# Will this change to a Trainium2 kernel pass its check?

The kernel runs 3 model parts in a row (pythia1b, helium, granmoe) on the 8 cores of one Trainium2 chip. It is written with Tile and Bass and kept as a source tree under src/, which a build step joins into one file. The check builds it, runs it in the instruction-level simulator with the race detector on, and compares the outputs with a reference. The source before the change passes.

## The change

~~~diff
--- a/src/pythia1b/plan.py
+++ b/src/pythia1b/plan.py
@@ -36,5 +36,5 @@
         self.y = [a("late", 6144 + 3072 * j, f"y{j}", [P, 8, HALF], BF, (0, 9)) for j in range(2)]
         self.own = [[a("small", 6144 + 768 * (1 - h) + 384 * j, f"own{h}{j}", [P, HALF], BF, (5, 10)) for j in range(2)] for h in range(2)]
         self.rows = [a("small", 8448 + 1024 * (1 - h), f"rows{h}", [Q, 2, 256], BF, (6, 10)) for h in range(2)]
-        self.all_rows = [a("early", 32768, "all_rows0", [Q, 2, 2048], BF, (9, 10)), k.nc.dram_tensor("y0_rows1", [Q, 2, 2048], BF)]
+        self.all_rows = [a("early", 32768, "all_rows0", [Q, 2, 2048], BF, (9, 10)), a("early", 40960, "all_rows1", [Q, 2, 2048], BF, (9, 10))]
 
--- a/src/schedule.py
+++ b/src/schedule.py
@@ -15,8 +15,8 @@
     k = Kernel(tc, ins, outs)
     setup.place(k)
     k.py, k.he, k.gr = PythiaPlan(k), HeliumPlan(k), GranmoePlan(k)
-    targets = [*k.py.recv[LATE], *k.py.recv[EARLY], *k.py.y, k.he.last_recv, k.gr.recv, k.he.all_rows, k.py.all_rows[EARLY]]
-    drams = [k.he.recv_dram[:, :, :, :], k.py.all_rows[LATE][:, :, :]]
+    targets = [*k.py.recv[LATE], *k.py.recv[EARLY], *k.py.y, k.he.last_recv, k.gr.recv, k.he.all_rows, *k.py.all_rows]
+    drams = [k.he.recv_dram[:, :, :, :]]
     with tc.manual_schedule():
         k.x = Exchange(k, [t[:] for t in targets] + drams, 14)
         first_rows(k)
@@ -43,6 +43,7 @@
     p = k.py
     with Section(k) as s:
         k.stream.run(s, helium_load.gate_up(k, 0))
+        k.stream.run(s, helium_load.gate_up(k, 1))
         scores.emit(k, s)
         up.tiles(k, s, LATE, (0, 1))
         mix.turn(k, s, LATE)
@@ -73,11 +74,9 @@
         up.tiles(k, s, EARLY, (3, 4, 5, 6, 7))
         rows.turn(k, s, p.own[LATE], p.rows[LATE])
 def helium(k):
-    p = k.py
     with Section(k) as s:
         gains = helium_norm.gains(k, s)
         wait(k.nc.sync, gains[8])
-        k.stream.run(s, helium_load.gate_up(k, 1))
         gate.emit(k, s, gains, helium_norm.squares(k, s), range(4))
     with Section(k) as s:
         gate.emit(k, s, None, None, range(4, 7))
@@ -87,8 +86,6 @@
         k.stream.run(s, granmoe_load.projections(k))
         k.stream.run(s, granmoe_load.cache(k, "v"))
         k.stream.run(s, granmoe_load.output(k))
-    k.x.gather_rows(p.all_rows[LATE][:, :, :], p.rows[LATE][:])
-    rows.store(k, k.nc.sync, p.all_rows[LATE], k.outs[0], 192)
     with Section(k) as s:
         helium_down.tiles(k, s, range(8))
     k.x.send(k.he.last_recv[:], k.he.last[:], repeat="R p d t -> S p R d t")
@@ -98,34 +95,36 @@
     k.x.send(k.he.recv_dram[:, :, :, :], k.he.part[:], rearrange="R p (S a) t -> S p R a t")
 def granmoe(k):
     p = k.py
+    k.x.gather_rows(p.all_rows[LATE][:], p.rows[LATE][:])
     with Section(k) as s:
         down.tiles(k, s, EARLY, EVEN)
     k.x.scatter_parts(p.recv[EARLY][0][:], p.part[EARLY][0][:])
     with Section(k) as s:
+        mark = k.stream.load(s, k.he.recv, k.he.recv[:], k.he.recv_dram[:, :, :, :])
+        s.frees(mark, k.he.recv_dram)
         keys.pairs(k, s, range(12))
-        down.tiles(k, s, EARLY, ODD[:2])
+        down.tiles(k, s, EARLY, ODD[:3])
         h, squared = granmoe_norm.rows(k, s)
-        down.tiles(k, s, EARLY, ODD[2:3])
+        down.tiles(k, s, EARLY, ODD[3:4])
         root = granmoe_norm.root(k, s, squared)
         there = granmoe_project.emit(k, s, h, root)
-        down.tiles(k, s, EARLY, ODD[3:4])
+        down.tiles(k, s, EARLY, ODD[4:5])
         new = granmoe_project.turn(k, s, there)
-        down.tiles(k, s, EARLY, ODD[4:5])
+        down.tiles(k, s, EARLY, ODD[5:6])
         there = granmoe_scores.emit(k, s)
-        down.tiles(k, s, EARLY, ODD[5:7])
-        there = granmoe_mix.turn(k, s, there)
-        down.tiles(k, s, EARLY, ODD[7:8])
+        down.tiles(k, s, EARLY, ODD[6:8])
     k.x.scatter_parts(p.recv[EARLY][1][:], p.part[EARLY][1][:])
     with Section(k) as s:
-        mark = k.stream.load(s, k.he.recv, k.he.recv[:], k.he.recv_dram[:, :, :, :])
-        s.frees(mark, k.he.recv_dram)
+        there = granmoe_mix.turn(k, s, there)
+        marks = [helium_fold.tile(k, s, 0)]
+        there = granmoe_mix.values(k, s, there, new)
+        marks.append(helium_fold.tile(k, s, 1))
+        output.project(k, s, there)
+    k.x.send(k.gr.recv[:], k.gr.part[:], repeat="R p n -> S p R n")
     with Section(k) as s:
-        there = granmoe_mix.values(k, s, there, new)
-        marks = [helium_fold.tile(k, s, j) for j in range(2)]
-        output.project(k, s, there)
         rows.turn(k, s, k.he.own, k.he.rows, *marks)
-    k.x.send(k.gr.recv[:], k.gr.part[:], repeat="R p n -> S p R n")
     k.x.gather_rows(k.he.all_rows[:], k.he.rows[:])
+    rows.store(k, k.nc.sync, p.all_rows[LATE], k.outs[0], 192)
 def ends(k):
     p = k.py
     with Section(k) as s:
~~~

## Review

The change moves all_rows1 from a DRAM tensor into SBUF at early 40960, moves helium gate_up(k, 1) earlier, and reorders the granmoe sections. What do the first 80 lines of the unchanged schedule order, and where do the sections and collectives stand?

~~~text
$ cat -n src/schedule.py | sed -n '1,80p'
1	from src.common import rows, setup
2	from src.common.exchange import Exchange
3	from src.common.kernel import Kernel
4	from src.common.order import Section, wait
5	from src.granmoe import keys, load as granmoe_load, mix as granmoe_mix, norm as granmoe_norm, output, project as granmoe_project
6	from src.granmoe import rotation, scores as granmoe_scores
7	from src.granmoe.plan import Plan as GranmoePlan
8	from src.helium import down as helium_down, fold as helium_fold, gate, load as helium_load, norm as helium_norm
9	from src.helium.plan import Plan as HeliumPlan
10	from src.pythia1b import down, fold, load, mix, norm, project, scores, tables, up
11	from src.pythia1b.config import EARLY, LATE
12	from src.pythia1b.plan import Plan as PythiaPlan
13	EVEN, ODD = range(0, 16, 2), range(1, 16, 2)
14	def run(tc, ins, outs):
15	    k = Kernel(tc, ins, outs)
16	    setup.place(k)
17	    k.py, k.he, k.gr = PythiaPlan(k), HeliumPlan(k), GranmoePlan(k)
18	    targets = [*k.py.recv[LATE], *k.py.recv[EARLY], *k.py.y, k.he.last_recv, k.gr.recv, k.he.all_rows, k.py.all_rows[EARLY]]
19	    drams = [k.he.recv_dram[:, :, :, :], k.py.all_rows[LATE][:, :, :]]
20	    with tc.manual_schedule():
21	        k.x = Exchange(k, [t[:] for t in targets] + drams, 14)
22	        first_rows(k)
23	        attention_and_late_rows(k)
24	        late_exchange(k)
25	        helium(k)
26	        granmoe(k)
27	        ends(k)
28	        k.x.close()
29	    k.arena.close()
30	def first_rows(k):
31	    weights = load.weights(k)
32	    setup.early(k)
33	    with Section(k) as s:
34	        load.rows(k, s)
35	        k.stream.batch(s, k.small[0], k.vectors[0].loads(), k.nc.scalar)
36	        k.stream.batch(s, k.small[1], k.vectors[1].loads() + load.angles(k) + granmoe_load.angles(k), k.nc.sync)
37	        k.stream.run(s, weights)
38	        norm.emit(k, s)
39	    load.residual(k)
40	    project.emit(k)
41	    rotation.emit(k)
42	def attention_and_late_rows(k):
43	    p = k.py
44	    with Section(k) as s:
45	        k.stream.run(s, helium_load.gate_up(k, 0))
46	        scores.emit(k, s)
47	        up.tiles(k, s, LATE, (0, 1))
48	        mix.turn(k, s, LATE)
49	        up.tiles(k, s, LATE, (2,))
50	        mix.values(k, s, LATE)
51	        up.tiles(k, s, LATE, (3,))
52	        mix.turn(k, s, EARLY)
53	        up.tiles(k, s, LATE, (4,))
54	        mix.values(k, s, EARLY)
55	        up.tiles(k, s, LATE, (5, 6, 7))
56	        s.frees(k.mark["scores"], p.q, p.k)
57	    with Section(k) as s:
58	        tables.residual(k, s)
59	    for j, which in enumerate((EVEN, ODD)):
60	        with Section(k) as s:
61	            down.tiles(k, s, LATE, which)
62	        k.x.scatter_parts(p.recv[LATE][j][:], p.part[LATE][j][:])
63	def late_exchange(k):
64	    p = k.py
65	    with Section(k) as s:
66	        up.tiles(k, s, EARLY, (0, 1, 2))
67	        fold.tile(k, s, LATE, 0)
68	    k.x.gather_tiles(p.y[0][:], p.own[LATE][0][:])
69	    with Section(k) as s:
70	        fold.tile(k, s, LATE, 1)
71	    k.x.gather_tiles(p.y[1][:], p.own[LATE][1][:])
72	    with Section(k) as s:
73	        up.tiles(k, s, EARLY, (3, 4, 5, 6, 7))
74	        rows.turn(k, s, p.own[LATE], p.rows[LATE])
75	def helium(k):
76	    p = k.py
77	    with Section(k) as s:
78	        gains = helium_norm.gains(k, s)
79	        wait(k.nc.sync, gains[8])
80	        k.stream.run(s, helium_load.gate_up(k, 1))
~~~

Pythia's plan puts all_rows0 at early 32768 with interval 9 to 10, and the change adds early 40960. What does the Helium plan hold in early, with which intervals?

~~~text
$ cat -n src/helium/plan.py | sed -n '1,60p'
1	from src.common.names import BF, F32, P
2	from src.helium.config import FF, K, PARTS, ROWS
3	class Plan:
4	    def __init__(self, k):
5	        a = k.arena.place
6	        self.w_gate = [a("early", at, f"w_gate{i}", [P, K, PARTS[i][1]], BF, (3, 7)) for i, at in enumerate((0, 32768))]
7	        self.w_up = [a("early", at, f"h_w_up{i}", [P, K, PARTS[i][1]], BF, (3, 7)) for i, at in enumerate((16384, 44544))]
8	        self.w_down = [a("mlp", 8192 * (1 + i), f"h_w_down{i}", [P, 2, 2048], BF, (7, 8)) for i in range(3)]
9	        self.w_down.append(a("mlp", 32768, "h_w_down3", [P, 1, 2048], BF, (7, 8)))
10	        self.g = [a("early", 56320 + 768 * i, f"g{i}", [P, ROWS], F32, (7, 7)) for i in range(2)]
11	        self.u = [a("early", 57856 + 768 * i, f"u{i}", [P, ROWS], F32, (7, 7)) for i in range(2)]
12	        self.root = a("early", 59392, "root", [P, ROWS], F32, (7, 7))
13	        self.sq = [a("hm", 9216 + 1536 * i, f"sq{i}", [P, 4, ROWS], BF, (7, 7)) for i in range(2)]
14	        self.h = [a("part", 6144 + 3072 * j, f"h{j}", [P, 8, ROWS], BF, (7, 7)) for j in range(2)]
15	        self.hid = [a("hid", 384 * f, f"h_hid{f}", [P, ROWS], BF, (7, 8)) for f in range(len(FF))]
16	        self.part = a("part", 6144, "h_part", [P, 16, ROWS], BF, (8, 9))
17	        self.recv = a("early", 8192, "h_recv", [P, 8, 2, ROWS], BF, (9, 10))
18	        self.recv_dram = k.nc.dram_tensor("h_recv_dram", [P, 8, 2, ROWS], BF)
19	        self.last = a("small", 11520, "last_part", [P, 8, 24], BF, (8, 9))
20	        self.last_recv = a("small", 0, "last_recv", [P, 8, 8, 24], BF, (0, 9))
21	        self.own = [a("small", 7680 + 384 * j, f"h_own{j}", [P, ROWS], BF, (9, 10)) for j in range(2)]
22	        self.rows = a("small", 10496, "h_rows", [96, 2, 256], BF, (9, 10))
23	        self.all_rows = a("early", 24576, "h_all_rows", [96, 2, 2048], BF, (9, 10))
~~~

w_gate1 at early 32768 and h_w_up1 at 44544 lie where all_rows1 goes, ending at phase 7. What does the arena do with the phases, and does anything follow them at run time?

~~~text
$ cat -n src/common/arena.py | sed -n '1,60p'
1	from concourse import mybir
2	from src.common.names import BF, F32
3	REGIONS = {
4	    "const": 2816,
5	    "late": 12288,
6	    "small": 12288,
7	    "mlp": 73728,
8	    "early": 61440,
9	    "hm": 12288,
10	    "att": 14592,
11	    "hid": 6144,
12	    "part": 12288,
13	    "tail": 4864,
14	}
15	class Arena:
16	    def __init__(self, nc):
17	        self.nc = nc
18	        self.base, at = (nc.sbuf_base + 31) // 32 * 32, 0
19	        self.guard = nc.sbuf_tensor("arena", [128, sum(REGIONS.values())], mybir.dt.uint8)
20	        self.guard.__enter__()
21	        self.start = {}
22	        for name, size in REGIONS.items():
23	            self.start[name] = at
24	            at += size
25	        self.placed = []
26	    def close(self):
27	        self.guard.__exit__(None, None, None)
28	    def place(self, region, at, name, shape, dtype, phases):
29	        size = {BF: 2, F32: 4}[dtype]
30	        for n in shape[1:]:
31	            size *= n
32	        assert at % 32 == 0 and at + size <= REGIONS[region], (name, at, size, REGIONS[region])
33	        lo = self.start[region] + at
34	        for other, a, b, life in self.placed:
35	            if lo < b and a < lo + size:
36	                assert phases[0] > life[1] or life[0] > phases[1], f"{name} {phases} meets {other} {life}"
37	        self.placed.append((name, lo, lo + size, phases))
38	        return self.nc.alloc_sbuf_tensor_at(name, shape, dtype, offset=self.base + lo)
~~~

The schedule imports Section and wait from order.py. What does a section order on entry and exit, and what does frees register?

~~~text
$ cat -n src/common/order.py | sed -n '1,70p'
1	class Count:
2	    def __init__(self, tc, name):
3	        self.name, self.sem = name, tc.alloc_semaphore(name)
4	        self.n = 0
5	        self.entry = 0
6	        self.seen = {}
7	    def up(self, inst, after=None, by=1):
8	        if after is not None and after[1] > after[0].entry:
9	            inst.wait_op(after[0].sem, after[1] - after[0].entry, "sem-ge")
10	        inst.then_inc(self.sem, by)
11	        self.n += by
12	        return self, self.n
13	def wait(engine, *marks):
14	    for mark in marks:
15	        if mark is None:
16	            continue
17	        count, value = mark
18	        if value > count.entry and value > count.seen.get(engine, 0):
19	            engine.wait_ge(count.sem, value - count.entry)
20	            count.seen[engine] = value
21	class Section:
22	    def __init__(self, k):
23	        self.k, self.done, self.last, self.constants = k, {}, {}, {}
24	    def __enter__(self):
25	        for count in self.k.counts:
26	            count.entry = count.n
27	            count.seen = {}
28	        self.guard = self.k.tc.tile_critical(done=self.done)
29	        self.guard.__enter__()
30	        self.banks = {}
31	        self.k.section = self
32	        return self
33	    def frees(self, mark, *tensors):
34	        count, value = mark
35	        assert value > count.entry, "a mark from before this section"
36	        for t in tensors:
37	            before = self.last.get((t.name, count.name))
38	            self.last[t.name, count.name] = (count, max(value, before[1] if before else 0), t)
39	    def __exit__(self, *exc):
40	        if exc[0] is None:
41	            for bank in self.banks.values():
42	                if bank.free is not None and bank.free[1] > bank.free[0].entry:
43	                    self.frees(bank.free, bank.tensor)
44	            for count, value, t in self.last.values():
45	                self.done.setdefault((count.sem, value - count.entry), []).append(t[:])
46	            for count in self.k.counts:
47	                if count.n > count.entry:
48	                    self.done.setdefault((count.sem, count.n - count.entry), [])
49	            if self.done:
50	                self.done[next(iter(self.done))].extend(t[:] for t in self.constants.values())
51	            self.k.section = None
52	        return self.guard.__exit__(*exc)
~~~

A section hands tile_critical its marks in done and resets count.entry; the arena compares declared phases where tensors share bytes. What does the exchange do with its targets, the number 14 and each collective?

~~~text
$ cat -n src/common/exchange.py | sed -n '1,40p'
1	ALL = [list(range(8))]
2	class Exchange:
3	    def __init__(self, k, targets, slots):
4	        self.k = k
5	        self.guard = k.tc.collective(replica_groups=ALL, shared_outs=targets, sems=slots)
6	        self.cc = self.guard.__enter__()
7	        self.slot = 0
8	    def close(self):
9	        self.guard.__exit__(None, None, None)
10	    def send(self, dst, src, **pattern):
11	        sem = self.cc.sems[self.slot]
12	        self.slot += 1
13	        inc = self.cc.remote_dma_broadcast_einops(dst, src, remote_sem=sem, **pattern)
14	        self.cc.wait_inc(sem, inc, acquire=[dst])
15	    def scatter_parts(self, dst, src):
16	        self.send(dst, src, rearrange="R p S t -> S p R t")
17	    def gather_tiles(self, dst, src):
18	        self.send(dst, src, repeat="R p t -> S p R t")
19	    def gather_rows(self, dst, src):
20	        self.send(dst, src, repeat="R p t f -> S p t (R f)")
~~~

Exchange.send at lines 10 to 14 writes peers' memory and names only dst in acquire. Hazard one: peers may write all_rows1 over live helium weights. Where does the library define the send and wait_inc?

~~~text
$ grep -rnE 'def remote_dma_broadcast_einops|def wait_inc|def collective|shared_outs' lib/concourse
(library or docs, not printed)
~~~

The grep pointed to tile.py, wait_inc at 727. On which engine does wait_inc run, and does it block that engine before the next send?

~~~text
$ cat -n lib/concourse/tile.py | sed -n '700,778p'
(library or docs, not printed)
~~~

By its docstring in tile.py, wait_inc on a semaphore that is not a kept one, without block_collective, executes no instruction itself; with block_collective=True, Pool waits and this collective's later sends stay behind. Hazard two: mix.turn now takes marks from a closed section, where wait skips values at or below entry. What do granmoe's turn and values wait for, and which tiles do they free?

~~~text
$ cat -n src/granmoe/mix.py | sed -n '1,60p'
1	from src.common import evacuate, transpose
2	from src.common.names import P
3	from src.common.order import wait
4	from src.granmoe.config import PAIRS, ROWS
5	TILES = [(0, 128), (1, 128), (2, 65)]
6	def turn(k, s, there):
7	    nc, p = k.nc, k.gr
8	    bank = k.banks.next(s)
9	    pairs = [(bank.b[0:n, 48 * j:48 * j + 48], p.p[:, P * j:P * j + n]) for j, n in TILES]
10	    done = transpose.into(k, bank, pairs, 48, there)
11	    evacuate.copy(k, nc.vector, bank, done, p.pt[:, 0:2, :], bank.b[:, 0:96])
12	    there = evacuate.copy(k, nc.vector, bank, done, p.pt[0:65, 2, :], bank.b[0:65, 96:144])
13	    s.frees(done, p.p)
14	    s.frees(there, p.pt)
15	    return there
16	def values(k, s, there, new):
17	    nc, p = k.nc, k.gr
18	    bank = k.banks.next(s)
19	    wait(nc.tensor, bank.free, there, new)
20	    for i in range(PAIRS):
21	        for j, n in TILES:
22	            v = p.v[j][0:n, 2 * i:2 * i + 2, :].rearrange("p b e -> p (b e)")
23	            inst = nc.tensor.matmul(bank.f[:, 4 * i:4 * i + 4], lhsT=v, rhs=p.pt[0:n, j, 4 * i:4 * i + 4], start=j == 0, stop=j == 2)
24	    done = k.pe.up(inst)
25	    wait(nc.vector, done, k.mark["mix0"])
26	    for d in range(2):
27	        r = slice(64 * d, 64 * d + 64)
28	        src = bank.f[r, 0:48].rearrange("p (i d g) -> p g i d", d=2, g=2)[:, :, :, d]
29	        there = k.dve.up(nc.vector.tensor_copy(out=p.mix[r].rearrange("p g (i d) -> p g i d", d=2)[:, :, :, d], in_=src))
30	    bank.free = there
31	    s.frees(done, p.pt, *p.v)
32	    s.frees(there, p.mix)
33	    return there
~~~

The mark that turn receives comes from granmoe_scores.emit, which now closes one section earlier. Which tiles does emit write and free, and with which mark?

~~~text
$ cat -n src/granmoe/scores.py | sed -n '1,60p'
1	from src.common import matmul, softmax
2	from src.granmoe.config import KEYS, PAIRS
3	def emit(k, s, *marks):
4	    p = k.gr
5	    bank = k.banks.next(s)
6	    out = bank.f[0:48, 0:KEYS]
7	    done = matmul.group(k, bank, out, [(p.qb[:, 48 * i:48 * i + 48], p.kt[:, i, :]) for i in range(PAIRS)], *marks)
8	    there = softmax.rows(k, bank, done, out, p.p[:], p.soft)
9	    s.frees(done, p.qb, p.kt)
10	    s.frees(there, p.p, p.soft)
11	    return there
~~~

p.p is freed by scores line 10, so its section lists it in done; a wait on the old mark in mix.turn's section is skipped (order.py line 18). Helium's gate reads w_gate1 and w_up1, the bytes under all_rows1. Which engine reads them, in which tiles, and which mark frees them?

~~~text
$ cat -n src/helium/gate.py | sed -n '1,60p'
1	from src.common.names import ACT, ALU, P
2	from src.common.order import wait
3	from src.helium.config import FF, K, ROWS
4	def half(k, s, bank, w, f, at, marks=None):
5	    nc, p, n = k.nc, k.he, FF[f]
6	    wait(nc.tensor, bank.free)
7	    order = [2 * r + j for j in range(2) for r in range(8)]
8	    for i, c in enumerate(order):
9	        wait(nc.tensor, marks and marks[i])
10	        inst = nc.tensor.matmul(bank.f[0:n, at:at + ROWS], lhsT=w[f // 4][:, c, f % 4 * P:f % 4 * P + n], rhs=p.h[c % 2][:, c // 2, :], start=i == 0, stop=i == K - 1)
11	    return k.pe.up(inst)
12	def finish(k, s, bank, f, up, root):
13	    nc, p, n = k.nc, k.he, FF[f]
14	    g, u = p.g[f % 2], p.u[f % 2]
15	    wait(nc.vector, up, root, k.mark.get(("g", f % 2)))
16	    a = k.dve.up(nc.vector.tensor_tensor(out=g[0:n], in0=bank.f[0:n, 0:ROWS], in1=p.root[0:n], op=ALU.mult))
17	    wait(nc.scalar, a)
18	    b = k.act.up(nc.scalar.activation(out=g[0:n], in_=g[0:n], func=ACT.Silu))
19	    bank.free = k.dve.up(nc.vector.tensor_tensor(out=u[0:n], in0=bank.f[0:n, ROWS:2 * ROWS], in1=p.root[0:n], op=ALU.mult))
20	    wait(nc.vector, b, bank.free)
21	    there = k.dve.up(nc.vector.tensor_tensor(out=p.hid[f][0:n], in0=g[0:n], in1=u[0:n], op=ALU.mult))
22	    k.mark["g", f % 2] = there
23	    s.frees(there, p.hid[f], g, u, p.root)
24	    s.frees(b, g)
25	def emit(k, s, gains, squares, which):
26	    p = k.he
27	    for f in which:
28	        bank = k.banks.next(s)
29	        half(k, s, bank, p.w_gate, f, 0, gains if f == 0 else None)
30	        if f == 0:
31	            next(squares), next(squares)
32	        up = half(k, s, bank, p.w_up, f, ROWS)
33	        if f == 0:
34	            next(squares), next(squares)
35	            k.mark["root"] = next(squares)
36	        finish(k, s, bank, f, up, k.mark["root"])
37	    s.frees(up, p.w_gate[f // 4], p.w_up[f // 4], *p.h)
~~~

Gate's PE reads w_gate and w_up (lines 4 to 11) and frees them at line 37. The chain from a core's gate to the sends of he.last and he.part decides when a peer is known to be past the gate. Which tiles does helium_down read and write, and on which engines?

~~~text
$ cat -n src/helium/down.py | sed -n '1,50p'
1	from src.common import evacuate, matmul
2	from src.common.names import P
3	from src.helium.config import FF, LAST, ROWS
4	def tile(k, s, d):
5	    nc, p = k.nc, k.he
6	    bank = k.banks.next(s)
7	    pairs = [(p.w_down[f // 2][0:n, f % 2, d * P:(d + 1) * P], p.hid[f][0:n]) for f, n in enumerate(FF)]
8	    done = matmul.group(k, bank, bank.f[:, 0:ROWS], pairs)
9	    if d < 8:
10	        first = evacuate.copy(k, nc.scalar, bank, done, p.last[:, d, :], bank.f[:, LAST])
11	        s.frees(first, p.last)
12	        there = evacuate.copy(k, nc.vector, bank, first, p.part[:, d, :], bank.f[:, 0:ROWS])
13	    else:
14	        there = evacuate.copy(k, nc.scalar if d % 2 else nc.vector, bank, done, p.part[:, d, :], bank.f[:, 0:ROWS])
15	    s.frees(there, p.part)
16	    return done
17	def tiles(k, s, which):
18	    p = k.he
19	    for d in which:
20	        done = tile(k, s, d)
21	    s.frees(done, *p.w_down, *p.hid)
~~~

Pool work between the sends is one thing that could order peers. Which lines of src put work on gpsimd or pass block_collective?

~~~text
$ grep -rnE 'gpsimd|block_collective|k\.pool|p\.last_recv|recv_dram|k\.he\.recv|last_recv|p\.recv\[|p\.recv\b' src
src/schedule.py:18:    targets = [*k.py.recv[LATE], *k.py.recv[EARLY], *k.py.y, k.he.last_recv, k.gr.recv, k.he.all_rows, k.py.all_rows[EARLY]]
src/schedule.py:19:    drams = [k.he.recv_dram[:, :, :, :], k.py.all_rows[LATE][:, :, :]]
src/schedule.py:62:        k.x.scatter_parts(p.recv[LATE][j][:], p.part[LATE][j][:])
src/schedule.py:94:    k.x.send(k.he.last_recv[:], k.he.last[:], repeat="R p d t -> S p R d t")
src/schedule.py:98:    k.x.send(k.he.recv_dram[:, :, :, :], k.he.part[:], rearrange="R p (S a) t -> S p R a t")
src/schedule.py:103:    k.x.scatter_parts(p.recv[EARLY][0][:], p.part[EARLY][0][:])
src/schedule.py:118:    k.x.scatter_parts(p.recv[EARLY][1][:], p.part[EARLY][1][:])
src/schedule.py:120:        mark = k.stream.load(s, k.he.recv, k.he.recv[:], k.he.recv_dram[:, :, :, :])
src/schedule.py:121:        s.frees(mark, k.he.recv_dram)
src/common/constants.py:3:    nc.gpsimd.memset(t, 1.0)
src/common/constants.py:5:    nc.gpsimd.affine_select(out=t, in_=t, pattern=[[-1, n]], compare_op=ALU.is_equal, fill=0.0, base=0, channel_multiplier=1)
src/common/constants.py:7:    nc.gpsimd.memset(t, 0.0)
src/common/constants.py:8:    nc.gpsimd.affine_select(out=t, in_=t, pattern=[[-1, 2 * rows]], compare_op=ALU.is_ge, fill=-1e30, base=0, channel_multiplier=1)
src/common/constants.py:10:    nc.gpsimd.memset(t, 0.0)
src/common/constants.py:12:    nc.gpsimd.affine_select(out=t, in_=t, pattern=[[-1, n]], compare_op=ALU.not_equal, fill=-1.0, base=-half, channel_multiplier=1)
src/common/constants.py:13:    nc.gpsimd.affine_select(out=t, in_=t, pattern=[[-1, n]], compare_op=ALU.not_equal, fill=1.0, base=half, channel_multiplier=1)
src/pythia1b/fold.py:6:    recv, out = p.recv[half][j], p.own[half][j]
src/pythia1b/load.py:12:    src = k.ins["pythia1b_x"][:, bass.ds(k.nc.gpsimd.partition_id() * 256, 256)]
src/pythia1b/load.py:13:    k.nc.gpsimd.dma_start(out=k.py.xc[:], in_=src.rearrange("(t p) n -> p t n", p=P))
src/granmoe/norm.py:12:        nc.tensor.matmul(out, lhsT=k.use(k.ident)[:], rhs=he.last_recv[:, r, :, :], start=r == 0, stop=False, skip_group_check=True)
src/granmoe/norm.py:22:    s.frees(done, he.last_recv, *k.py.y)
src/granmoe/output.py:22:    done = fold.parts(k, bank, bank.f[:, 0:K * ROWS], [p.recv[:, r, :] for r in range(8)])
src/granmoe/output.py:26:    s.frees(done, p.recv)
src/granmoe/rotation.py:5:    nc.gpsimd.memset(p.sel[:], 0.0)
src/granmoe/rotation.py:6:    nc.gpsimd.memset(p.swp[:], 0.0)
src/granmoe/rotation.py:11:                nc.gpsimd.affine_select(out=out, in_=out, pattern=[[-1, hi - lo]], compare_op=ALU.not_equal, fill=fill, base=base - 64 * g, channel_multiplier=1)
src/granmoe/keys.py:18:    s.frees(k.pool.up(k.nc.gpsimd.memset(t[64:128], 0.0)), t)
src/helium/plan.py:18:        self.recv_dram = k.nc.dram_tensor("h_recv_dram", [P, 8, 2, ROWS], BF)
src/helium/plan.py:20:        self.last_recv = a("small", 0, "last_recv", [P, 8, 8, 24], BF, (0, 9))
src/helium/fold.py:8:    done = fold.parts(k, bank, bank.f[:, 0:ROWS], [p.recv[:, r, j, :] for r in range(8)])
src/helium/fold.py:10:    s.frees(done, p.recv)
~~~

The listing shows no block_collective, and gpsimd in constants, rotation, pythia1b/load.py and keys.py. The detector's cross-core rule was not shown. What does the run show for peers' writes into all_rows1 against gate's reads of helium weights?

## Verdict

1. all_rows1 moves from DRAM to early 40960 to 49152 (2 x 2048 x 2 = 8192 bytes). It lies on w_gate1 (from 32768) and h_w_up1 (from 44544), helium/plan.py lines 6 and 7. Phases (9, 10) and (3, 7) satisfy the arena, which orders nothing at run time.
2. On one core, the core's own gate probably precedes its send.
3. gather_rows also writes seven peers. Its source, rows[LATE], is made in late_exchange, before any helium gate. The sends of he.last and he.part ahead of it need local tiles. exchange.py line 14 makes a wait_inc that does not block.
4. A peer's gate (gate.py line 10) may therefore still read the weights, or its loads may still write them, with no order against the landing. Formerly the target was DRAM. he.all_rows likely has a safe chain, since its source needs parts sent after each gate.
5. mix.turn takes p.p across a section; scores.py line 10 frees it, so its section lists it in done (order.py lines 44 and 45): closed. helium_fold is open; banks are open.
6. The remote write weighs most: data race.

Forecast: data race.

## The check

~~~text
tile_stack_pythia1b_helium_granmoe.py: 48 modules, 1287 lines
E   concourse.bass_interp.WorkerRaceCondition: Worker process crashed during simulation: 1 (exit code 1), 2 (exit code 1), 3 (exit code 1), 4 (exit code 1), 5 (exit code 1), 6 (exit code 1), 7 (exit code 1), 8 (exit code 1)
E   Worker 1 raised bass_rust.RaceCondition: Multi-core race on timed_kernel/all_rows1_176: prior op issued by core 0, current op issued by core 6 (detected on core 0)
E   WRITE(timed_kernel/all_rows1_176) without proper synchronization with prior op READ(timed_kernel/w_gate1_178) which is core 0 PE instruction #833, but this WRITE is only synchronized with core 0 PE instructions through #589.
E   Prior Instruction I-1730 :  PE Matmult out=[dt.float32@bank2_set:[[512, 128], [1, 192]]] in=[dt.bfloat16@timed_kernel/h1_193_set+1344:[[1536, 128], [1, 192]], dt.bfloat16@timed_kernel/w_gate1_178_set+5520:[[5888, 128], [1, 128]]] start_tensor_calc=False stop_tensor_calc=True tile_size=(128, 128) tile_position=(0, 0)  update:S[pe]++1 layer=timed_kernel
E   Current Instruction I-2074 :  PL RemoteDMABroadcastHostgenTriggerAnt wait:S[DMAHOSTGEN3_88]>=16 out=[dt.bfloat16@timed_kernel/all_rows1_176_set:[[4096, 96], [1, 4096]]] in=[dt.bfloat16@timed_kernel/rows1_174_set:[[512, 96], [1, 512]]] contiguous_bytes=512 remote_sem=124 remote_sem_name=collective_6_88 local_sem_update=SyncUpdate(sync_type='semaphore', id=145, ant_name='DMAHOSTGEN3_88', update_mode='sem-add-imm', update_value=16, update_reg=None) src_stride_d=0 src_stride_i=262144 src_stride_j=512 dst_stride_s=512 dst_stride_i=262144 dst_stride_j=4096 dim_i=96 dim_j=2 dst_shared=False cce=0 cce_dtype=0 replica_group_size=8 port_peer_only=False  layer=timed_kernel
E   Prior READ AP: PhysicalAccessPattern(ap=[[5888, 128], [1, 128]], offset=5520, dtype=dt.bfloat16, dynamic_ap_info=None, memref='timed_kernel/w_gate1_178', memsetref='timed_kernel/w_gate1_178_set', shape_register=None, bass_ap=None)
E   Current WRITE AP: PhysicalAccessPattern(ap=[[4096, 96], [2048, 2], [1, 256]], offset=1536, dtype=dt.bfloat16, dynamic_ap_info=None, memref='timed_kernel/all_rows1_176', memsetref='timed_kernel/all_rows1_176_set', shape_register=None, bass_ap=None)
E   Shadow view of prior READ:1176
E   Shadow view of current WRITE:1402
E   Prior Instruction Traceback:
E     File "test_sim_stack_pythia1b_helium_granmoe.py", line 1161, in test_tile_stack_pythia1b_helium_granmoe
E       _rtest()
E     File "test_sim_stack_pythia1b_helium_granmoe.py", line 867, in test_tile_stack_pythia1b_helium_granmoe
E       _ret = tile_stack_pythia1b_helium_granmoe_kernel(tc, ins, outs)
E     File "src/main.py:15, in tile_stack_pythia1b_helium_granmoe_kernel
E       schedule__run(tc, ins, outs)
E     File "src/schedule.py:25, in schedule__run
E       schedule__helium(k)
E     File "src/schedule.py:82, in schedule__helium
E       helium_gate__emit(k, s, None, None, range(4, 7))
E     File "src/helium/gate.py:29, in helium_gate__emit
E       helium_gate__half(k, s, bank, p.w_gate, f, 0, gains if f == 0 else None)
E     File "src/helium/gate.py:10, in helium_gate__half
E       inst = nc.tensor.matmul(bank.f[0:n, at:at + helium_config__ROWS], lhsT=w[f // 4][:, c, f % 4 * common_names__P:f % 4 * common_names__P + n], rhs=p.h[c % 2][:, c // 2, :], start=i == 0, stop=i == helium_config__K - 1)
E   Current Instruction Traceback:
E     File "test_sim_stack_pythia1b_helium_granmoe.py", line 1161, in test_tile_stack_pythia1b_helium_granmoe
E       _rtest()
E     File "test_sim_stack_pythia1b_helium_granmoe.py", line 867, in test_tile_stack_pythia1b_helium_granmoe
E       _ret = tile_stack_pythia1b_helium_granmoe_kernel(tc, ins, outs)
E     File "src/main.py:15, in tile_stack_pythia1b_helium_granmoe_kernel
E       schedule__run(tc, ins, outs)
E     File "src/schedule.py:26, in schedule__run
E       schedule__granmoe(k)
E     File "src/schedule.py:98, in schedule__granmoe
E       k.x.gather_rows(p.all_rows[pythia1b_config__LATE][:], p.rows[pythia1b_config__LATE][:])
E     File "src/common/exchange.py:20, in gather_rows
E       self.send(dst, src, repeat="R p t f -> S p t (R f)")
E     File "src/common/exchange.py:13, in send
E       inc = self.cc.remote_dma_broadcast_einops(dst, src, remote_sem=sem, **pattern)
E     File "concourse/tile.py", line 989, in remote_dma_broadcast_einops
E     File "concourse/bass.py", line 830, in remote_dma_broadcast_einops
E   (The other workers' errors are in this exception's `raised`, and on stderr.)
1 failed
~~~

## Finding the cause

The check named a peer's all_rows1 write against core 0's PE read of w_gate1 at gate.py line 10. A later place for the send may carry the missing order. In norm.py, which engine reads last_recv and what follows it?

~~~text
$ cat -n src/granmoe/norm.py | sed -n '1,40p'
1	from src.common import fold, rms, setup
2	from src.common.names import ACT, ALU
3	from src.common.order import wait
4	from src.granmoe.config import EPS, K, ROWS
5	from src.helium.config import LAST
6	def rows(k, s):
7	    nc, p, he = k.nc, k.gr, k.he
8	    bank = k.banks.next(s)
9	    wait(nc.tensor, bank.free)
10	    out = bank.f[:, 0:K * ROWS]
11	    for r in range(8):
12	        nc.tensor.matmul(out, lhsT=k.use(k.ident)[:], rhs=he.last_recv[:, r, :, :], start=r == 0, stop=False, skip_group_check=True)
13	    for j in range(2):
14	        inst = nc.tensor.matmul(out.rearrange("p (r j t) -> p r j t", r=4, j=2)[:, :, j, :], lhsT=k.ident[:], rhs=k.py.y[j][:, 0:4, LAST], start=False, stop=j == 1, skip_group_check=True)
15	    done = k.pe.up(inst)
16	    wait(nc.vector, done)
17	    bank.free = there = k.dve.up(nc.vector.tensor_copy(out=p.y1[:], in_=out))
18	    wait(nc.scalar, there)
19	    squared = k.act.up(nc.scalar.activation(out=p.sq[:], in_=p.y1[:], func=ACT.Square))
20	    gain = setup.columns(k, "granmoe_g_a", K).unsqueeze(2).to_broadcast([128, K, ROWS])
21	    h = k.dve.up(nc.vector.tensor_tensor(out=p.h[:], in0=p.y1[:], in1=gain, op=ALU.mult), after=there)
22	    s.frees(done, he.last_recv, *k.py.y)
23	    s.frees(h, p.y1, p.h)
24	    s.frees(squared, p.y1)
25	    return h, squared
26	def root(k, s, squared):
27	    p = k.gr
28	    bank = k.banks.next(s)
29	    summed = rms.add_squares(k, bank.f[:, 0:ROWS], [p.sq[:, c, :] for c in range(K)], True, True, bank.free, squared)
30	    there = rms.inverse_root(k, bank, summed, bank.f[:, 0:ROWS], p.root[:], 128 * K, k.use(k.eps)[:, 0:1])
31	    s.frees(summed, p.sq)
32	    s.frees(there, p.root)
33	    return there
~~~

The message shows core 6's send synchronized with core 0's PE only through instruction 589. Which engines make the part that scatter_parts sends, and which mark frees it in pythia1b's down?

~~~text
$ cat -n src/pythia1b/down.py | sed -n '1,40p'
1	from src.common import evacuate, matmul
2	from src.common.names import P
3	from src.pythia1b.config import FF_TILES, HALF, HEAD_TILES
4	def tile(k, s, half, d):
5	    nc, p = k.nc, k.py
6	    bank = k.banks.next(s)
7	    cols = slice(d * P, (d + 1) * P)
8	    pairs = [(p.w_o[:, m, cols], p.mix[half][:, m, :]) for m in range(HEAD_TILES)]
9	    pairs += [(p.w_down[f // 2][:, f % 2, cols], p.hid[half][f][:]) for f in range(FF_TILES)]
10	    done = matmul.group(k, bank, bank.f[:, 0:HALF], pairs)
11	    engine = nc.scalar if d // 2 % 2 else nc.vector
12	    there = evacuate.copy(k, engine, bank, done, p.part[half][d % 2][:, d // 2, :], bank.f[:, 0:HALF])
13	    s.frees(there, p.part[half][d % 2])
14	    return done
15	def tiles(k, s, half, which):
16	    p = k.py
17	    for d in which:
18	        done = tile(k, s, half, d)
19	    s.frees(done, p.w_o, *p.w_down, p.mix[half], *p.hid[half])
~~~

The traceback puts the send at schedule.py line 98 of the changed file. What stands around it now, and after which send would its order be carried by a peer's arrival?

~~~text
$ cat -n src/schedule.py | sed -n '74,141p'
74	        up.tiles(k, s, EARLY, (3, 4, 5, 6, 7))
75	        rows.turn(k, s, p.own[LATE], p.rows[LATE])
76	def helium(k):
77	    with Section(k) as s:
78	        gains = helium_norm.gains(k, s)
79	        wait(k.nc.sync, gains[8])
80	        gate.emit(k, s, gains, helium_norm.squares(k, s), range(4))
81	    with Section(k) as s:
82	        gate.emit(k, s, None, None, range(4, 7))
83	        keys.pad(k, s)
84	        k.stream.run(s, helium_load.down(k))
85	        k.stream.run(s, granmoe_load.cache(k, "k"))
86	        k.stream.run(s, granmoe_load.projections(k))
87	        k.stream.run(s, granmoe_load.cache(k, "v"))
88	        k.stream.run(s, granmoe_load.output(k))
89	    with Section(k) as s:
90	        helium_down.tiles(k, s, range(8))
91	    k.x.send(k.he.last_recv[:], k.he.last[:], repeat="R p d t -> S p R d t")
92	    with Section(k) as s:
93	        helium_down.tiles(k, s, range(8, 16))
94	        output.zeros(k, s)
95	    k.x.send(k.he.recv_dram[:, :, :, :], k.he.part[:], rearrange="R p (S a) t -> S p R a t")
96	def granmoe(k):
97	    p = k.py
98	    k.x.gather_rows(p.all_rows[LATE][:], p.rows[LATE][:])
99	    with Section(k) as s:
100	        down.tiles(k, s, EARLY, EVEN)
101	    k.x.scatter_parts(p.recv[EARLY][0][:], p.part[EARLY][0][:])
102	    with Section(k) as s:
103	        mark = k.stream.load(s, k.he.recv, k.he.recv[:], k.he.recv_dram[:, :, :, :])
104	        s.frees(mark, k.he.recv_dram)
105	        keys.pairs(k, s, range(12))
106	        down.tiles(k, s, EARLY, ODD[:3])
107	        h, squared = granmoe_norm.rows(k, s)
108	        down.tiles(k, s, EARLY, ODD[3:4])
109	        root = granmoe_norm.root(k, s, squared)
110	        there = granmoe_project.emit(k, s, h, root)
111	        down.tiles(k, s, EARLY, ODD[4:5])
112	        new = granmoe_project.turn(k, s, there)
113	        down.tiles(k, s, EARLY, ODD[5:6])
114	        there = granmoe_scores.emit(k, s)
115	        down.tiles(k, s, EARLY, ODD[6:8])
116	    k.x.scatter_parts(p.recv[EARLY][1][:], p.part[EARLY][1][:])
117	    with Section(k) as s:
118	        there = granmoe_mix.turn(k, s, there)
119	        marks = [helium_fold.tile(k, s, 0)]
120	        there = granmoe_mix.values(k, s, there, new)
121	        marks.append(helium_fold.tile(k, s, 1))
122	        output.project(k, s, there)
123	    k.x.send(k.gr.recv[:], k.gr.part[:], repeat="R p n -> S p R n")
124	    with Section(k) as s:
125	        rows.turn(k, s, k.he.own, k.he.rows, *marks)
126	    k.x.gather_rows(k.he.all_rows[:], k.he.rows[:])
127	    rows.store(k, k.nc.sync, p.all_rows[LATE], k.outs[0], 192)
128	def ends(k):
129	    p = k.py
130	    with Section(k) as s:
131	        fold.tile(k, s, EARLY, 0)
132	    with Section(k) as s:
133	        there = fold.tile(k, s, EARLY, 1)
134	        rows.turn(k, s, p.own[EARLY], p.rows[EARLY], there)
135	    k.x.gather_rows(p.all_rows[EARLY][:], p.rows[EARLY][:])
136	    with Section(k) as s:
137	        output.finish(k, s)
138	    k.nc.scalar.dma_start(out=k.outs[2][:, :], in_=k.gr.rows[:])
139	    rows.store(k, k.nc.sync, k.he.all_rows, k.outs[1], 0)
140	    rows.store(k, k.nc.sync, p.all_rows[EARLY], k.outs[0], 0)
~~~

The chain needs the count that a PE group raises. How do matmul.group and its marks order PE work?

~~~text
$ grep -rnE . src/common/matmul.py
1:from src.common.order import wait
2:def group(k, bank, out, pairs, *marks):
3:    nc = k.nc
4:    wait(nc.tensor, bank.free, *marks)
5:    last = len(pairs) - 1
6:    for i, (left, right) in enumerate(pairs):
7:        inst = nc.tensor.matmul(out, lhsT=left, rhs=right, start=i == 0, stop=i == last)
8:    return k.pe.up(inst)
~~~

The evacuation decides what the send of part can wait for. Which marks does evacuate.copy raise, and after which?

~~~text
$ grep -rnE . src/common/evacuate.py
1:from src.common.names import ACT, ALU
2:from src.common.order import wait
3:def copy(k, engine, bank, ready, out, in_):
4:    wait(engine, ready)
5:    if engine is k.nc.scalar:
6:        bank.free = k.act.up(engine.copy(out=out, in_=in_))
7:    else:
8:        bank.free = k.dve.up(engine.tensor_copy(out=out, in_=in_))
9:    return bank.free
10:def add_column(k, engine, bank, ready, out, in_, column):
11:    wait(engine, ready)
12:    if engine is k.nc.scalar:
13:        bank.free = k.act.up(engine.activation(out=out, in_=in_, func=ACT.Identity, bias=column, scale=1.0))
14:    else:
15:        bank.free = k.dve.up(engine.tensor_scalar_add(out, in_, column))
16:    return bank.free
17:def add_tensor(k, bank, ready, out, in_, other, column=None):
18:    nc = k.nc
19:    wait(nc.vector, ready)
20:    if column is None:
21:        inst = nc.vector.tensor_tensor(out=out, in0=in_, in1=other, op=ALU.add)
22:    else:
23:        inst = nc.vector.scalar_tensor_tensor(out=out, in0=in_, scalar=column, in1=other, op0=ALU.add, op1=ALU.add)
24:    bank.free = k.dve.up(inst)
25:    return bank.free
26:def add_then_scale(k, bank, ready, out, in_, column, factor):
27:    wait(k.nc.vector, ready)
28:    bank.free = k.dve.up(k.nc.vector.tensor_scalar(out=out, in0=in_, scalar1=column, scalar2=factor, op0=ALU.add, op1=ALU.mult))
29:    return bank.free
~~~

norm.py line 12 shows PE reading last_recv, and down.py line 12 shows ODD parts leaving through scalar or vector after later PE groups, so the second early scatter carries a peer's arrival. Does the run accept the all_rows1 send directly after that scatter?

The check names a write into all_rows1 on core 0, issued by core 6, against core 0's PE matmul reading w_gate1 (gate.py line 10). plan.py of the change put all_rows1 at early 40960, over bytes of w_gate1 and h_w_up1. schedule.py line 98 sends it after he.last and he.part, and its source, rows[LATE], precedes the gate. The wait_inc of exchange.py line 14 does not hold Pool, so core 6 may send without knowing that core 0 has passed its gate. A safe point exists: norm.py line 12 makes PE wait for last_recv, which peers send after helium_down's tiles 0 to 7, behind their gates on PE. The tiles ODD[3:8] follow on PE, and the scatter at line 116 needs their copies, so a send placed behind it follows every peer's gate.

~~~diff
--- a/src/schedule.py
+++ b/src/schedule.py
@@ -95,7 +95,6 @@
     k.x.send(k.he.recv_dram[:, :, :, :], k.he.part[:], rearrange="R p (S a) t -> S p R a t")
 def granmoe(k):
     p = k.py
-    k.x.gather_rows(p.all_rows[LATE][:], p.rows[LATE][:])
     with Section(k) as s:
         down.tiles(k, s, EARLY, EVEN)
     k.x.scatter_parts(p.recv[EARLY][0][:], p.part[EARLY][0][:])
@@ -114,6 +113,7 @@
         there = granmoe_scores.emit(k, s)
         down.tiles(k, s, EARLY, ODD[6:8])
     k.x.scatter_parts(p.recv[EARLY][1][:], p.part[EARLY][1][:])
+    k.x.gather_rows(p.all_rows[LATE][:], p.rows[LATE][:])
     with Section(k) as s:
         there = granmoe_mix.turn(k, s, there)
         marks = [helium_fold.tile(k, s, 0)]
~~~

The race on all_rows1 against w_gate1 is expected to vanish, since Pool sends only after copies that follow PE's read of last_recv. The kernel likely passes; a further fault in the reordered sections, not yet seen behind the first race, would be the likeliest exception.

~~~text
tile_stack_pythia1b_helium_granmoe.py: 48 modules, 1287 lines
Relative error of output 0 in the simulator: 4.121e-03
Relative error of output 1 in the simulator: 4.894e-03
Relative error of output 2 in the simulator: 5.015e-03
1 passed
~~~

The fix was run again with one part left out at a time (lines of the changed kernel):
- src/schedule.py:98: needed; without it: E   concourse.bass_interp.WorkerRaceCondition: Worker process crashed during simulation: 1 (exit code 1), 2 (exit code 1), 3 (exit code 1), 4 (exit code 1), 5 (exit code 1), 6 (exit code 1), 7 (exit c
- src/schedule.py:117: needed; without it: E   concourse.bass_interp.WorkerFailure: Worker process crashed during simulation: 5 (exit code 1), 7 (exit code 1), 8 (exit code 1)

## Why

The change in src/pythia1b/plan.py put all_rows1 at early 40960, over bytes of w_gate1 and h_w_up1. Its send, at src/schedule.py line 98, reads rows[LATE], made before the helium gate. The check named core 6's write on core 0 against a PE read of w_gate1, instruction 833, with synchronization only through 589. With the placement kept, moving that send behind the second early scatter passed: tiles ODD[3:8] of that scatter follow PE's read of last_recv in src/granmoe/norm.py, which peers send after their gates. The runs do not isolate this chain from the other work between the two places. In these runs the send of all_rows1 into weight bytes failed ahead of that chain and held behind it; before the change, its target lay in DRAM, off those bytes.

Read before the verdict: src/schedule.py:1-80, src/helium/plan.py:1-60, src/common/arena.py:1-60, src/common/order.py:1-70, src/common/exchange.py:1-40, lib/concourse/tile.py:700-778, src/granmoe/mix.py:1-60, src/granmoe/scores.py:1-60, src/helium/gate.py:1-60, src/helium/down.py:1-50.
